# Will this change to a Trainium2 kernel pass its check?

The kernel runs 3 model parts in a row (pe, gru, lumina) on the 8 cores of one Trainium2 chip. It is written with Tile and Bass and kept as a source tree under src/, which a build step joins into one file. The check builds it, runs it in the instruction-level simulator with the race detector on, and compares the outputs with a reference. The source before the change passes.

## The change

~~~diff
--- a/src/lumina/layer.py
+++ b/src/lumina/layer.py
@@ -3,11 +3,8 @@
     for key, out, in_ in load.output_weights(k):
         k.stream.push(key, out, in_, [(k.pe, k.up_done[7])])
 def prefetch_late(k):
-    for key, pieces in load.mlp_weights(k)[:2]:
+    for key, pieces in load.mlp_weights(k):
         k.stream.pieces(key, pieces, [(k.pe, k.down_done)], 3)
-def prefetch_last(k):
-    k.x.arrived(k.sp, "nall")
-    k.stream.pieces(*load.mlp_weights(k)[2])
 class Angles:
     def __init__(self, k):
         self.batch, self.mark = enter.load_angles(k), None
--- a/src/lumina/load.py
+++ b/src/lumina/load.py
@@ -17,7 +17,7 @@
         src = rows(k, name)
         out.append((key, [(dst[:, c], src[:, c]) for c in range(src.shape[1])]))
     src = rows(k, "lumina_w_down")
-    out.append(("l_down", [(sb.l_w_down[:, :, at : at + 512], src[:, :, at : at + 512]) for at in range(0, 1536, 512)]))
+    out.append(("l_down", [(sb.l_w_down[:, c, at : at + 512], src[:, c, at : at + 512]) for c in range(src.shape[1]) for at in range(0, 1536, 512)]))
     return out
 def angles(k, batch):
     for i, name in enumerate(("lumina_cos", "lumina_sin")):
--- a/src/pe/attention.py
+++ b/src/pe/attention.py
@@ -5,7 +5,7 @@
 BANKS_NARROW, BANKS_WIDE, BANKS_FIRST = banks.of("max")[:1], banks.of("max")[1:2], banks.of("max_first")[::2]
 BANKS_SCORE, BANKS_OUT, BANKS_EARLY = banks.of("score"), banks.of("out"), banks.of("tile")
 JOBS = [(j, h) for j in range(len(CHUNKS)) for h in range(2)]
-SPARE = 9
+WAIT, SPARE = 2, 11
 EARLY = 2
 LATER = (1, 3)
 class State:
@@ -20,7 +20,7 @@
             units = second if i < EARLY else [unit for pair in zip(first, second) for unit in pair]
             self.maxes += [units[0], *([row] if row else []), *units[1:]]
             row = finish
-        self.maxes.append(row)
+        self.maxes += [lambda: None, row]
     def early(self, k, count):
         for _ in range(count):
             self.first.pop(0)()
@@ -106,7 +106,7 @@
             score(k, s, *units[i])
         if i in p.late:
             p.late[i]()
-        while maxes and len(maxes) > beside - (i + 1) * beside / (len(units) - SPARE):
+        while maxes and len(maxes) > beside - (i + 1 - WAIT) * beside / (len(units) - SPARE - WAIT):
             maxes.pop(0)()
             if not maxes:
                 last = after_maxes()
--- a/src/pe/layer.py
+++ b/src/pe/layer.py
@@ -45,8 +45,9 @@
             k.stream.push(key, out, in_)
     projected.late[1] = load_behind_projections
     def after_maxes():
-        own.append(output.Own(k, loads.own, s.narrow.read[s.narrow.count - 1]))
+        own.append(output.Own(k, loads.own, s.wide.read[s.wide.count - 1]))
         def column(j):
+            k.pe.after(*s.narrow.read[s.narrow.count - 1])
             k.mod = mod.columns(k, silu, (j,))
         calls = [*(lambda j=j: column(j) for j in range(9)), lambda: own.append(mod.keep(k, k.mod))]
         for i, call in enumerate(own[0].calls()):
--- a/src/schedule.py
+++ b/src/schedule.py
@@ -37,7 +37,6 @@
         project.seed(k, folded, (1,))
         enter.blank_rows(k)
         k.x.arrived(k.pool, "nall")
-        lumina.prefetch_last(k)
         y0.send(k, 0, 128, sb.pe_y0n[:, 0, 0:896], (k.act, wide))
         y0.send(k, 128, 32, sb.pe_y0n[0:32, 1, 0:896], (k.act, narrow))
         y1.send(k, 64, 32, sb.g_y1[0:32, 1], (k.act, last))
~~~

## Review

The change moves the l_down prefetch from prefetch_last into prefetch_late, splits it by row chunk, and alters the pacing in attention.py and after_maxes. Which lines of src/ name prefetch_late, prefetch_last, mlp_weights, l_down, down_done and stream.pieces?

~~~text
$ grep -rnE 'prefetch_late|prefetch_last|mlp_weights|l_down|l_w_down|down_done|stream\.pieces|def pieces' src
src/main.py:19:        self.up_done, self.wo_done, self.down_done, self.cols, self.mod, self.norms, self.send_free = {}, 0, 0, 0, 0, None, 0
src/pe/mlp.py:51:    k.down_done = k.pe.n
src/schedule.py:24:        g, late = gru.run(k, entry, lambda: lumina.prefetch_late(k), folded, angles.make)
src/schedule.py:40:        lumina.prefetch_last(k)
src/common/stages.py:1:STAGES = ("start", "qkv", "att", "wo", "up", "down", "gru", "gru_out", "l_in", "l_qkv", "l_att", "l_wo", "l_ff", "l_down", "end")
src/common/banks.py:52:    ("part2", (3, 4, 5, 7), "l_down", "l_down", ()),
src/common/banks.py:53:    ("sum2", (0, 6), "l_down", "l_down", ()),
src/common/banks.py:54:    ("rows2", (1, 2), "l_down", "l_down", ()),
src/common/stream.py:17:    def pieces(self, key, parts, free=(), most=LANES):
src/lumina/layer.py:5:def prefetch_late(k):
src/lumina/layer.py:6:    for key, pieces in load.mlp_weights(k)[:2]:
src/lumina/layer.py:7:        k.stream.pieces(key, pieces, [(k.pe, k.down_done)], 3)
src/lumina/layer.py:8:def prefetch_last(k):
src/lumina/layer.py:10:    k.stream.pieces(*load.mlp_weights(k)[2])
src/lumina/mlp.py:32:    k.stream.wait(k.pe, "l_down")
src/lumina/mlp.py:40:            inst = nc.tensor.matmul(ps, lhsT=sb.l_w_down[:, j, m * P : (m + 1) * P], rhs=sb.l_hid[:, j], start=(j == 0), stop=(j == HC - 1))
src/lumina/plan.py:12:    ("l_w_down", W0 + 72192, (P, 4, 1536), BF, "gru", "l_down"),
src/lumina/plan.py:38:    ("l_recv", V0, (P, 8, 384), BF, "l_in", "l_down"),
src/lumina/plan.py:54:    ("l_send", V0 + 43552, (P, 8, 12, 32), BF, "l_wo", "l_down"),
src/lumina/plan.py:55:    ("l_x2", V0 + 18432, (P, 12, 32), F32, "l_wo", "l_down"),
src/lumina/plan.py:61:    ("l_hid", V0 + 24064, (P, 4, 256), BF, "l_ff", "l_down"),
src/lumina/plan.py:63:    ("l_c2", V0 + 28160, (P, 12, 32), F32, "l_down", "l_down"),
src/lumina/plan.py:64:    ("l_y", V0 + 29696, (P, 12, 32), BF, "l_down", "end"),
src/lumina/plan.py:65:    ("l_yn", V0 + 30464, (32, 1536), BF, "l_down", "end"),
src/lumina/plan.py:73:    "k_mats", "l_mod", "l_recv", "l_x2", "l_h2all", "l_w_gate", "l_w_up", "l_w_down", "l_sg", "l_hid", "l_send", "l_c2", "l_y", "l_yn",
src/lumina/enter.py:41:    k.pool.after(k.pe, k.down_done)
src/lumina/enter.py:49:    k.pool.after(k.pe, k.down_done)
src/lumina/load.py:14:def mlp_weights(k):
src/lumina/load.py:20:    out.append(("l_down", [(sb.l_w_down[:, :, at : at + 512], src[:, :, at : at + 512]) for at in range(0, 1536, 512)]))
~~~

The grep showed l_w_down at W0 + 72192 from stage gru to l_down in lumina/plan.py line 12, read in lumina/mlp.py line 40 after a wait on key l_down at line 32. What do the stream's pieces and wait do with parts, free and most in src/common/stream.py?

~~~text
$ cat -n src/common/stream.py | sed -n '1,70p'
1	LANES = 6
2	class Stream:
3	    def __init__(self, tc, sp):
4	        self.sp = sp
5	        self.sems = [tc.alloc_semaphore(f"stream_{i}") for i in range(LANES)]
6	        self.count = 0
7	        self.at = {}
8	    def push(self, key, out, in_, free=(), most=LANES):
9	        i, lane = self.count, self.count % LANES
10	        if i >= most:
11	            self.arrived(self.sp, i - most)
12	        for line, mark in free:
13	            self.sp.after(line, mark)
14	        self.sp.e.dma_start(out=out, in_=in_).then_inc(self.sems[lane], 16)
15	        self.at[key] = i
16	        self.count += 1
17	    def pieces(self, key, parts, free=(), most=LANES):
18	        for i, (out, in_) in enumerate(parts):
19	            self.push((key, i), out, in_, free, most)
20	        self.at[key] = self.count - 1, len(parts)
21	    def each(self, loads, most, chunks, free=()):
22	        for key, out, in_ in loads:
23	            parts = [(out[:, i : i + chunks], in_[:, i : i + chunks]) for i in range(0, out.shape[1], chunks)]
24	            self.pieces(key, parts, free, most)
25	    def wait(self, line, key):
26	        last, count = self.at[key] if isinstance(self.at[key], tuple) else (self.at[key], 1)
27	        for i in range(max(last - count + 1, last - LANES + 1), last + 1):
28	            self.arrived(line, i)
29	    def arrived(self, line, i):
30	        lane, value = i % LANES, 16 * (i // LANES + 1)
31	        name = f"stream_{lane}"
32	        if line.seen.get(name, 0) < value:
33	            line.e.wait_ge(self.sems[lane], value)
34	            line.seen[name] = value
~~~

Stream.push waits on SP for load i - most and for each free mark, pieces waits per part, and wait covers at most the last six loads of its key. The grep named src/lumina/plan.py as the placement of the l_ tiles. Which tiles lie at W0 + 72192 and beside it, with what stages, and which offsets do V0 and W0 have?

~~~text
$ cat -n src/lumina/plan.py | sed -n '1,80p'
1	from src.common.names import BF, F32, P
2	from src.pe.plan import A0, W_DN
3	W0 = 68608
4	V0 = 4096
5	L0, L1 = A0, A0 + 29184 + 18048
6	ROWS = (
7	    ("l_w_qkv", W0, (P, 12, 576), BF, "down", "l_qkv"),
8	    ("l_w_o", W0 + 13824, (P, 2, 1536), BF, "down", "l_wo"),
9	    ("l_w_mod", W_DN + 32768, (P, 12, 1152), BF, "att", "wo"),
10	    ("l_w_gate", W0 + 47616, (P, 12, 512), BF, "gru", "l_ff"),
11	    ("l_w_up", W0 + 59904, (P, 12, 512), BF, "gru", "l_ff"),
12	    ("l_w_down", W0 + 72192, (P, 4, 1536), BF, "gru", "l_down"),
13	    ("l_silu", 3264, (P, 12), BF, "start", "wo"),
14	    ("l_modown", 3296, (P, 9), F32, "start", "gru"),
15	    ("l_mod", 3360, (P, 8, 9), F32, "start", "end"),
16	    ("l_g1", 3648, (P, 12), F32, "start", "end"),
17	    ("l_g2", 3712, (P, 12), F32, "start", "end"),
18	    ("l_th", 3776, (P, 12), F32, "start", "gru"),
19	    ("l_c0", 3872, (P, 12), F32, "start", "gru"),
20	    ("l_nT", L0 + 25856, (P, 6, 32), BF, "l_in", "l_in"),
21	    ("l_cx", L0 + 26240, (P, 6, 32), F32, "l_in", "l_in"),
22	    ("l_sqx", L0 + 27008, (P, 6, 32), BF, "l_in", "l_in"),
23	    ("l_rx", L0 + 27392, (P, 2, 32), F32, "l_in", "l_in"),
24	    ("l_nall", L0 + 7680, (P, 8, 6, 32), BF, "up", "l_qkv"),
25	    ("l_sh", 3936, (P, 12), BF, "start", "end"),
26	    ("l_brow", W0 + 22272, (P, 576), BF, "gru", "l_qkv"),
27	    ("l_f0", L0 + 5120, (P, 576), F32, "gru", "l_in"),
28	    ("l_f1", L0 + 10752, (P, 576), F32, "gru", "l_in"),
29	    ("l_f2", L0 + 13056, (P, 576), F32, "gru", "l_in"),
30	    ("l_f3", L0 + 15360, (P, 576), F32, "gru", "l_in"),
31	    ("l_f4", L0 + 52480, (P, 576), F32, "gru", "l_in"),
32	    ("l_f5", W0 + 19968, (P, 576), F32, "gru", "l_in"),
33	    ("l_xT", L1, (P, 12, 32), BF, "l_in", "l_wo"),
34	    ("l_angx", W0 + 84480, (P, 8, 2, 32, 2), BF, "gru", "l_in"),
35	    ("l_angn", L0 + 7424, (P, 2, 2, 32), BF, "up", "l_in"),
36	    ("l_cosT", W0 + 86784, (P, 256), BF, "gru", "l_qkv"),
37	    ("l_sinT", W0 + 87296, (P, 256), BF, "gru", "l_qkv"),
38	    ("l_recv", V0, (P, 8, 384), BF, "l_in", "l_down"),
39	    ("l_h2all", V0 + 6144, (P, 8, 12, 32), BF, "l_in", "l_ff"),
40	    ("l_sq", V0 + 18432, (P, 3, 256), BF, "l_qkv", "l_qkv"),
41	    ("l_rs", V0 + 19968, (P, 3, 256), F32, "l_qkv", "l_qkv"),
42	    ("l_ln", V0 + 23040, (P, 3, 256), F32, "l_qkv", "l_qkv"),
43	    ("l_qg", V0 + 26112, (P, 3, 256), BF, "l_qkv", "l_qkv"),
44	    ("l_t1", V0 + 27648, (P, 3, 256), BF, "l_qkv", "l_qkv"),
45	    ("l_t2", V0 + 29184, (P, 3, 256), BF, "l_qkv", "l_qkv"),
46	    ("l_qa", W_DN + 19456, (P, 3, 256), BF, "gru", "l_att"),
47	    ("l_ka", W_DN + 20992, (P, 3, 256), BF, "gru", "l_att"),
48	    ("l_va", W_DN + 22528, (P, 2, 3, 128), BF, "gru", "l_att"),
49	    ("l_PT", V0 + 35328, (P, 3, 2, 256), BF, "l_att", "l_att"),
50	    ("l_lnr", V0 + 38400, (P, 2, 256), F32, "l_att", "l_att"),
51	    ("l_rl", V0 + 40448, (P, 2, 256), F32, "l_att", "l_att"),
52	    ("l_m2", V0 + 42496, (P, 6), BF, "l_att", "l_att"),
53	    ("l_mix", V0 + 42528, (P, 2, 256), BF, "l_in", "l_wo"),
54	    ("l_send", V0 + 43552, (P, 8, 12, 32), BF, "l_wo", "l_down"),
55	    ("l_x2", V0 + 18432, (P, 12, 32), F32, "l_wo", "l_down"),
56	    ("l_x2b", V0 + 19968, (P, 12, 32), BF, "l_wo", "l_wo"),
57	    ("l_c", V0 + 20736, (P, 12, 32), F32, "l_wo", "l_wo"),
58	    ("l_sq2", V0 + 22272, (P, 12, 32), BF, "l_wo", "l_wo"),
59	    ("l_rstd", V0 + 23040, (P, 2, 32), F32, "l_wo", "l_wo"),
60	    ("l_h2", V0 + 23296, (P, 12, 32), BF, "l_wo", "l_wo"),
61	    ("l_hid", V0 + 24064, (P, 4, 256), BF, "l_ff", "l_down"),
62	    ("l_sg", V0 + 26112, (P, 2, 256), F32, "l_ff", "l_ff"),
63	    ("l_c2", V0 + 28160, (P, 12, 32), F32, "l_down", "l_down"),
64	    ("l_y", V0 + 29696, (P, 12, 32), BF, "l_down", "end"),
65	    ("l_yn", V0 + 30464, (32, 1536), BF, "l_down", "end"),
66	)
67	AFTER_TRUNK = ("l_recv", "l_h2all", "l_PT", "l_lnr", "l_rl", "l_m2", "l_send", "l_x2", "l_x2b", "l_c", "l_sq2", "l_rstd", "l_h2", "l_hid", "l_sg", "l_c2", "l_y", "l_yn", "g_yT")
68	def trunk_use(rows):
69	    return [row[0] for row in rows if row[0] not in AFTER_TRUNK]
70	HEADS_USE = ("k_mats", "k_minus", "pe_y0", "g_hT", "g_w_o", "g_b_o", "g_yT", "l_qa", "l_ka", "l_va", "l_m2", "l_PT", "l_lnr", "l_rl", "l_mix", "l_w_o", "l_send", "l_recv")
71	MIDDLE_USE = ("k_mats", "k_eps", "g_yT", "g_y1", "l_mod", "l_g2", "l_recv", "l_x2", "l_xT", "l_x2b", "l_c", "l_sq2", "l_rstd", "l_h2", "l_h2all")
72	TAIL_USE = (
73	    "k_mats", "l_mod", "l_recv", "l_x2", "l_h2all", "l_w_gate", "l_w_up", "l_w_down", "l_sg", "l_hid", "l_send", "l_c2", "l_y", "l_yn",
74	)
~~~

The plan gives l_w_down the bytes from W0 + 72192, and l_angx starts at W0 + 84480 and so lies above it. The change replaces a constant of src/pe/attention.py, adds an empty entry to the maxima and shifts their pacing. Which banks, marks and pops does src/pe/attention.py use?

~~~text
$ cat -n src/pe/attention.py | sed -n '1,80p'
1	from src.common import banks, softmax, tables
2	from src.common.names import AXIS, P
3	from src.pe.config import CHUNKS, SCALE, TILES
4	PIECES = ((0, 512), (512, 768))
5	BANKS_NARROW, BANKS_WIDE, BANKS_FIRST = banks.of("max")[:1], banks.of("max")[1:2], banks.of("max_first")[::2]
6	BANKS_SCORE, BANKS_OUT, BANKS_EARLY = banks.of("score"), banks.of("out"), banks.of("tile")
7	JOBS = [(j, h) for j in range(len(CHUNKS)) for h in range(2)]
8	SPARE = 9
9	EARLY = 2
10	LATER = (1, 3)
11	class State:
12	    def __init__(self, k):
13	        self.narrow, self.wide, self.wide_first = (softmax.Pass(slots) for slots in (BANKS_NARROW, BANKS_WIDE, BANKS_FIRST))
14	        self.score_ring, self.early_ring = softmax.Pass(BANKS_SCORE), softmax.Pass(BANKS_EARLY)
15	        self.rows, self.scored, self.weighed, self.inverse, self.divided = {}, {}, {}, {}, {}
16	        self.first, self.maxes, row = [], [], None
17	        for i, job in enumerate(JOBS):
18	            first, second, finish = max_units(k, self, job, i < EARLY)
19	            self.first += first if i < EARLY else []
20	            units = second if i < EARLY else [unit for pair in zip(first, second) for unit in pair]
21	            self.maxes += [units[0], *([row] if row else []), *units[1:]]
22	            row = finish
23	        self.maxes.append(row)
24	    def early(self, k, count):
25	        for _ in range(count):
26	            self.first.pop(0)()
27	def max_units(k, s, job, early):
28	    sb, nc = k.sb, k.nc
29	    j, h = job
30	    _, _, t0, n, _, _ = CHUNKS[j]
31	    tiles = n // P
32	    m, marks = sb.pe_m1[:, h, 0:tiles], []
33	    def unit(t, i):
34	        k0, width = PIECES[i]
35	        ring = ((s.early_ring if early else s.narrow), (s.wide if s.score_ring.count else s.wide_first))[i]
36	        softmax.max_unit(k, ring, sb.pe_qa[:, h, t0 + t * P : t0 + (t + 1) * P], sb.pe_ka[:, h], k0, width, sb.pe_m2[:, h, t, i : i + 1])
37	        if (t, i) == (tiles - 1, 1):
38	            k.dve.after(*ring.read[ring.count - 1])
39	            marks.append(k.dve.mark(nc.vector.reduce_max(out=m, in_=sb.pe_m2[:, h, 0:tiles], axis=AXIS.X)))
40	    def finish():
41	        copier = k.dve if s.score_ring.count else k.act
42	        s.rows[job] = copier, softmax.max_rows(k, m, marks[0], tiles, s.narrow, sb.pe_qa[64:65, h, t0 : t0 + n], copier)
43	    return [lambda t=t: unit(t, 0) for t in range(tiles)], [lambda t=t: unit(t, 1) for t in range(tiles)], finish
44	def units_of(job):
45	    tiles = 512 // CHUNKS[job[0]][3]
46	    return [(job, t, tiles) for t in range(0, TILES, tiles)]
47	def score(k, s, job, t, tiles):
48	    sb, (j, h) = k.sb, job
49	    _, _, t0, n, _, _ = CHUNKS[j]
50	    probs = (sb.pe_PT0, sb.pe_PT1)[h]
51	    if t == 0:
52	        k.pe.after(*s.rows[job])
53	    free = (k.pe, s.weighed.get((j - 1, h, t + tiles - 1)))
54	    keys = [sb.pe_ka[:, h, u * P : (u + 1) * P] for u in range(t, t + tiles)]
55	    s.scored[job, t] = softmax.score_unit(k, s.score_ring, sb.pe_qa[:, h, t0 : t0 + n], keys, n, SCALE, probs[:, t : t + tiles, 0:n], free)
56	def value(k, s, job, t, tiles):
57	    sb, (j, h) = k.sb, job
58	    n = CHUNKS[j][3]
59	    probs = (sb.pe_PT0, sb.pe_PT1)[h]
60	    if t == 0:
61	        k.pe.after(k.dve, s.divided.get((j - 1, h)))
62	    for u in range(t, t + tiles):
63	        s.weighed[j, h, u] = softmax.value_unit(k, sb.bank(BANKS_OUT[h])[:, 0:n], sb.pe_va[:, u, h * P : h * P + P], probs[:, u, 0:n], s.scored[job, t], u == 0, u == TILES - 1)
64	def invert(k, s, job):
65	    sb, (j, h) = k.sb, job
66	    n = CHUNKS[j][3]
67	    mine, sums = softmax.halves(h == 1)
68	    k.act.after(k.pe, s.weighed[j, h, TILES - 1])
69	    k.act.after(k.dve, s.divided.get((j - 1, h)))
70	    k.act.chain(softmax.log(k, sb.pe_ln[mine, 0:n], sb.bank(BANKS_OUT[h])[sums, 0:n]))
71	    s.inverse[job] = k.act.mark(softmax.inverse(k, sb.pe_rl[mine, 0:n], sb.pe_ln[mine, 0:n]))
72	def divide(k, s, job):
73	    sb, (j, h) = k.sb, job
74	    _, _, _, n, each, own = CHUNKS[j]
75	    mine = softmax.halves(h == 1)[0]
76	    src = sb.bank(BANKS_OUT[h])[mine, 0:n].rearrange("p (c w) -> p c w", w=each)
77	    rec = sb.pe_rl[mine, 0:n].rearrange("p (c w) -> p c w", w=each)
78	    k.dve.after(k.act, s.inverse[job])
79	    s.divided[job] = k.dve.mark(k.nc.vector.tensor_mul(sb.pe_mix[mine, :, own : own + each], src, rec))
80	    if h == 1:
~~~

Those lines did not show run in attention.py, which starts past line 80; after_maxes builds output.Own and nine mod columns. How do run and its pacing loop drive maxes, late and after_maxes?

~~~text
$ cat -n src/pe/attention.py | sed -n '78,135p'
78	    k.dve.after(k.act, s.inverse[job])
79	    s.divided[job] = k.dve.mark(k.nc.vector.tensor_mul(sb.pe_mix[mine, :, own : own + each], src, rec))
80	    if h == 1:
81	        k.pool.after(k.dve, s.divided[job])
82	        k.x.scatter(f"mix{j}", sb.pe_mixall[:, :, own : own + each], sb.pe_mix[:, :, own : own + each])
83	def begin(k, p, n):
84	    for which in range(2):
85	        p.turns[0, which].hold(k.pe)
86	    k.pe.after(k.pool, p.blank)
87	    k.pe.after(k.act, n.copied[TILES - 1])
88	    return State(k)
89	def run(k, p, s, after_maxes):
90	    for i in (1, 2):
91	        p.turns[i, 1].hold(k.pe)
92	    for which in range(2):
93	        k.pe.after(k.act, p.raw[2, which])
94	    k.pe.after(*s.early_ring.read[s.early_ring.count - 1])
95	    tables.use(k, tables.ATTENTION)
96	    maxes = s.maxes
97	    units = [unit for job in JOBS for unit in units_of(job)]
98	    later, last = {}, []
99	    for call in p.beside:
100	        maxes.pop(0)()
101	        call()
102	    k.pe.after(*s.wide_first.read[s.wide_first.count - 1])
103	    beside = len(maxes)
104	    for i in range(len(units) + 2 + LATER[-1]):
105	        if i < len(units):
106	            score(k, s, *units[i])
107	        if i in p.late:
108	            p.late[i]()
109	        while maxes and len(maxes) > beside - (i + 1) * beside / (len(units) - SPARE):
110	            maxes.pop(0)()
111	            if not maxes:
112	                last = after_maxes()
113	        if last:
114	            last.pop(0)()
115	        if 2 <= i < len(units) + 2:
116	            job, t, tiles = units[i - 2]
117	            k.pe.after(k.dve, p.values[2])
118	            value(k, s, job, t, tiles)
119	            if t + tiles == TILES:
120	                later[i + LATER[0]] = lambda job=job: invert(k, s, job)
121	                later[i + LATER[1]] = lambda job=job: divide(k, s, job)
122	        if i in later:
123	            later[i]()
124	    return s
~~~

src/pe/attention.py has narrow and wide rings built on banks.of("max"). Which banks do max, max_first, mod, own and the other names hold, and in which stages are they live?

~~~text
$ cat -n src/common/banks.py | sed -n '1,80p'
1	from src.common.stages import STAGES
2	ROWS = (
3	    ("tile", (0, 1), "start", "qkv", ()),
4	    ("q", (2,), "start", "qkv", ()),
5	    ("k", (3,), "start", "qkv", ()),
6	    ("pair", (4, 5), "start", "qkv", ()),
7	    ("v", (6,), "start", "qkv", ()),
8	    ("spare", (7,), "start", "qkv", ()),
9	    ("max", (0, 1, 2), "att", "att", ()),
10	    ("max_first", (1, 2, 3, 4), "att", "att", ("max",)),
11	    ("score", (3, 4, 5), "att", "att", ("max_first",)),
12	    ("out", (6, 7), "att", "att", ()),
13	    ("own", (1, 2), "att", "att", ("max", "max_first")),
14	    ("mod", (0,), "att", "att", ("max",)),
15	    ("wo", (0, 1, 2, 3), "wo", "wo", ()),
16	    ("norm_b", (0, 1), "wo", "wo", ("wo",)),
17	    ("wo_b", (6,), "wo", "wo", ()),
18	    ("norm", (4, 5), "wo", "wo", ()),
19	    ("warm_wo", (3,), "wo", "wo", ("wo",)),
20	    ("up", (0, 1, 2, 3, 6, 7, 4, 5), "up", "up", ()),
21	    ("down", (0, 1, 2, 3), "down", "down", ()),
22	    ("rows0", (4, 7), "gru_out", "gru_out", ()),
23	    ("gate_rx", (0, 1), "gru", "gru", ()),
24	    ("gate_z", (2, 3), "gru", "gru", ()),
25	    ("gate_h", (4,), "gru", "gru", ()),
26	    ("state", (5, 6), "down", "gru", ()),
27	    ("warm_gru", (7,), "gru", "gru", ()),
28	    ("shift", (7, 3), "gru", "gru", ("gate_z", "warm_gru")),
29	    ("angles", (1,), "gru", "gru", ("gate_rx",)),
30	    ("late", (1, 3), "gru", "gru_out", ("gate_rx", "gate_z", "shift", "angles")),
31	    ("norm_x", (0, 2), "gru_out", "l_in", ()),
32	    ("rows1_late", (5,), "gru_out", "l_in", ()),
33	    ("down_last", (5,), "l_in", "l_in", ("rows1_late",)),
34	    ("warm_in", (3,), "l_in", "l_in", ()),
35	    ("pack", (0, 1, 2), "l_qkv", "l_qkv", ()),
36	    ("mean", (3, 4), "l_qkv", "l_qkv", ()),
37	    ("rows0_last", (5,), "l_qkv", "l_qkv", ()),
38	    ("l_v", (6, 7), "l_qkv", "l_qkv", ()),
39	    ("l_score", (0, 1, 2), "l_att", "l_att", ()),
40	    ("l_max", (3, 4, 5), "l_att", "l_att", ()),
41	    ("l_out", (3, 4, 5), "l_att", "l_att", ("l_max",)),
42	    ("l_row", (6, 7), "l_att", "l_att", ()),
43	    ("warm_att", (7,), "l_att", "l_att", ("l_row",)),
44	    ("early", (7,), "l_att", "l_att", ("l_row", "warm_att")),
45	    ("part", (0, 1, 2, 6), "l_wo", "l_wo", ()),
46	    ("sum", (7, 0), "l_wo", "l_wo", ("part",)),
47	    ("rows1_early", (2,), "l_wo", "l_wo", ("part",)),
48	    ("l_norm", (3, 4), "l_wo", "l_wo", ()),
49	    ("warm_wo2", (5,), "l_wo", "l_wo", ()),
50	    ("gate", (0, 2), "l_ff", "l_ff", ()),
51	    ("gated", (1, 6), "l_ff", "l_ff", ()),
52	    ("part2", (3, 4, 5, 7), "l_down", "l_down", ()),
53	    ("sum2", (0, 6), "l_down", "l_down", ()),
54	    ("rows2", (1, 2), "l_down", "l_down", ()),
55	)
56	def checked(rows):
57	    stage, table = STAGES.index, {}
58	    for i, (name, banks, first, last, _) in enumerate(rows):
59	        for other, others, a, b, _ in rows[:i]:
60	            meet = stage(first) <= stage(b) and stage(a) <= stage(last) and set(banks) & set(others)
61	            assert not meet or other in rows[i][4], (other, name)
62	        table[name] = banks
63	    return table
64	TABLE = checked(ROWS)
65	def of(name):
66	    banks = TABLE[name]
67	    return banks[0] if len(banks) == 1 else banks
~~~

The one slot of narrow is bank 0, and the one slot of wide starts at bank 1, for pieces of 768 columns. Which marks do the passes keep, and which engine reads each bank?

~~~text
$ cat -n src/common/softmax.py | sed -n '1,60p'
1	from src.common.names import ACT, AXIS, P
2	class Pass:
3	    def __init__(self, banks):
4	        self.banks, self.count, self.written, self.read = banks, 0, {}, {}
5	    def take(self, k):
6	        u = self.count
7	        self.count += 1
8	        if u >= len(self.banks):
9	            k.pe.after(*self.read[u - len(self.banks)])
10	        return u, self.banks[u % len(self.banks)]
11	def max_unit(k, ring, q, keys, k0, n, out):
12	    nc = k.nc
13	    u, bank = ring.take(k)
14	    ps = k.sb.bank(bank, -(-n // 512))
15	    for at in range(0, n, 512):
16	        m = min(512, n - at)
17	        inst = nc.tensor.matmul(ps[:, at : at + m], lhsT=q, rhs=keys[:, k0 + at : k0 + at + m], start=True, stop=True)
18	    ring.written[u] = k.pe.mark(inst)
19	    k.dve.after(k.pe, ring.written[u])
20	    ring.read[u] = (k.dve, k.dve.mark(nc.vector.reduce_max(out=out, in_=ps[:, 0:n], axis=AXIS.X)))
21	def max_rows(k, m, mark, count, ring, q_row, copier):
22	    nc = k.nc
23	    u, bank = ring.take(k)
24	    ps = k.sb.bank(bank)[64:65, 0 : count * P]
25	    k.pe.after(k.dve, mark)
26	    for i in range(count):
27	        inst = nc.tensor.matmul(ps[:, i * P : (i + 1) * P], lhsT=m[:, i : i + 1], rhs=k.sb.k_minus[:, :], start=True, stop=True)
28	    ring.written[u] = k.pe.mark(inst)
29	    copier.after(k.pe, ring.written[u])
30	    copy = nc.scalar.copy if copier is k.act else nc.vector.tensor_copy
31	    ring.read[u] = (copier, copier.mark(copy(q_row, ps)))
32	    return ring.read[u][1]
33	def score_unit(k, ring, q, keys, n, scale, probs, probs_free):
34	    nc = k.nc
35	    u, bank = ring.take(k)
36	    ps = k.sb.bank(bank)[:, 0 : len(keys) * n].rearrange("p (t n) -> p t n", n=n)
37	    for t, tile in enumerate(keys):
38	        inst = nc.tensor.matmul(ps[:, t], lhsT=tile, rhs=q, start=True, stop=True)
39	    ring.written[u] = k.pe.mark(inst)
40	    k.act.after(k.pe, ring.written[u])
41	    k.act.after(*probs_free)
42	    ring.read[u] = (k.act, k.act.mark(nc.scalar.activation(out=probs, in_=ps, func=ACT.Exp, scale=scale)))
43	    return ring.read[u][1]
44	def value_unit(k, out, values, probs, probs_mark, first, last):
45	    k.pe.after(k.act, probs_mark)
46	    return k.pe.mark(k.nc.tensor.matmul(out, lhsT=values, rhs=probs, start=first, stop=last))
47	def halves(odd):
48	    return (slice(64, 128), slice(0, 64)) if odd else (slice(0, 64), slice(64, 128))
49	def log(k, out, sums):
50	    return k.nc.scalar.activation(out=out, in_=sums, func=ACT.Ln)
51	def inverse(k, out, logs):
52	    return k.nc.scalar.activation(out=out, in_=logs, func=ACT.Exp, scale=-1.0)
~~~

The change gives output.Own the wide marks in place of the narrow ones and adds a PE wait before each mod column; own is on banks 1 and 2, beside mod on bank 0. Which waits does Own of src/pe/output.py use and what do its calls write?

~~~text
$ cat -n src/pe/output.py | sed -n '1,60p'
1	from src.common import banks, consts, norm, vectors
2	from src.common.names import ALU, P
3	from src.pe.config import EPS, KC, OWN, WIDTH
4	BANKS, BANK_B, BANKS_OWN, BANKS_NORM, BANKS_NORM_B = (banks.of(name) for name in ("wo", "wo_b", "own", "norm", "norm_b"))
5	A, B = slice(0, P), slice(P, OWN)
6	class Own:
7	    def __init__(self, k, batch, free):
8	        self.k = k
9	        batch.done(k.pe)
10	        k.pe.after(*free)
11	    def calls(self):
12	        return [lambda i=i: self.quarter(i) for i in range(4)]
13	    def quarter(self, i):
14	        k, nc, sb, half = self.k, self.k.nc, self.k.sb, i // 2
15	        ps = sb.bank_bf(BANKS_OWN[half])[:, 0 : 4 * OWN].rearrange("p (k t) -> p k t", k=4)
16	        for c in (2 * i, 2 * i + 1):
17	            nc.tensor.transpose(ps[:, c % 4, 0:P], sb.pe_xo[:, 0, c * P : (c + 1) * P], sb.k_ident[:, :])
18	            inst = nc.tensor.transpose(ps[:, c % 4, P:OWN], sb.pe_xo[:, 1, c * P : (c + 1) * P], sb.k_ident[:, 0:32])
19	        if i % 2:
20	            k.dve.after(k.pe, k.pe.mark(inst))
21	            k.dve.after(k.pool, k.cols)
22	            rows = slice(4 * half, 4 * half + 4)
23	            bias = sb.v_bols[:, rows].unsqueeze(2).broadcast_to([P, 4, OWN])
24	            self.mark = k.dve.mark(nc.vector.tensor_tensor(out=sb.pe_x2e[:, rows], in0=ps, in1=bias, op=ALU.add))
25	def first_tokens(k, x_mark):
26	    nc, sb = k.nc, k.sb
27	    for j in range(2):
28	        k.x.arrived(k.pe, f"mix{j}")
29	    for i in range(2):
30	        k.stream.wait(k.pe, f"w_o{i}")
31	    k.pe.after(k.dve, x_mark)
32	    k.dve.after(k.dve, x_mark)
33	    read, parts = {}, []
34	    for m in range(KC):
35	        ps = sb.bank(BANKS[m % 4])[:, 0:P]
36	        k.pe.after(k.dve, read.get(m - 4))
37	        for r in range(KC):
38	            inst = nc.tensor.matmul(ps, lhsT=sb.w_o[:, r, m * P : (m + 1) * P], rhs=sb.pe_mixall[:, r, A], start=(r == 0), stop=(r == KC - 1))
39	        k.dve.after(k.pe, k.pe.mark(inst))
40	        x = sb.pe_x2e[:, m, A]
41	        read[m] = k.dve.mark(nc.vector.scalar_tensor_tensor(out=x, in0=ps, scalar=vectors.col(k, "pe_ls_a", m), in1=x, op0=ALU.mult, op1=ALU.add))
42	        k.act.after(k.dve, read[m])
43	        parts.append((sb.pe_x2b[:, m, A], k.act, k.act.mark(nc.scalar.copy(sb.pe_x2b[:, m, A], x))))
44	    return read[KC - 1], parts
45	def last_tokens(k):
46	    nc, sb = k.nc, k.sb
47	    k.x.arrived(k.pe, "mix2")
48	    n = OWN - P
49	    ps = sb.bank(BANK_B)[:, 0 : KC * n].rearrange("p (m t) -> p m t", t=n)
50	    for m in range(KC):
51	        for r in range(KC):
52	            w = sb.w_o[:, r, m * P : (m + 1) * P]
53	            inst = nc.tensor.matmul(ps[:, m], lhsT=w, rhs=sb.pe_mixall[:, r, B], start=m + r == 0, stop=r == KC - 1, skip_group_check=True)
54	    k.wo_done = k.pe.mark(inst)
55	    k.dve.after(k.pe, k.wo_done)
56	    x, t, scale = sb.pe_x2e[:, :, B], sb.pe_cb[:, :, :], vectors.col(k, "pe_ls_a", 0, KC).unsqueeze(2).broadcast_to([P, KC, n])
57	    k.dve.chain(nc.vector.tensor_mul(t, ps, scale))
58	    mark = k.dve.mark(nc.vector.tensor_add(x, t, x))
59	    k.act.after(k.dve, mark)
60	    return mark, (k.act, k.act.mark(nc.scalar.copy(sb.pe_x2b[:, :, B], x)))
~~~

W0 is 68608 and l_w_down covers 72192 to 84480 above it; attention.py takes CHUNKS and TILES from src/pe/config.py. Which constants does src/pe/config.py set, and which rows of src/pe/plan.py up to line 31 are placed against W_DN or A0?

~~~text
$ grep -rnE '^[A-Z_0-9, ]+ = |W0|W_DN|A0 \+|, A0' src
src/main.py:10:EIGHT = ("core_a", "core_b", "hbm")
src/pe/first.py:5:IDLE = {0: 10, 1: 3, 2: 3, 3: 3}
src/pe/config.py:2:TOKENS, WIDTH, HIDDEN = 1280, 1024, 4096
src/pe/config.py:3:KC = WIDTH // P
src/pe/config.py:4:TILES = TOKENS // P
src/pe/config.py:5:OWN = TOKENS // CORES
src/pe/config.py:6:EPS = 1e-5
src/pe/config.py:7:SCALE = 0.125
src/pe/config.py:8:CHUNKS = ((0, 4, 0, 512, 64, 0), (4, 4, 512, 512, 64, 64), (8, 2, 1024, 256, 32, 128))
src/pe/output.py:4:BANKS, BANK_B, BANKS_OWN, BANKS_NORM, BANKS_NORM_B = (banks.of(name) for name in ("wo", "wo_b", "own", "norm", "norm_b"))
src/pe/output.py:5:A, B = slice(0, P), slice(P, OWN)
src/pe/mlp.py:5:HC = HIDDEN // P
src/pe/mlp.py:6:BANKS, BANKS_DOWN, BANK_LAST = banks.of("up"), banks.of("down"), banks.of("down_last")
src/pe/project.py:4:BANK_Q, BANK_K, BANKS_TURN, BANK_V, BANK_SPARE = (banks.of(n) for n in ("q", "k", "pair", "v", "spare"))
src/pe/plan.py:2:W_QKV, W_O, W_UP, W_DN, A0 = 4096, 10240, 26624, 92160, 157696
src/pe/plan.py:3:X_TILES = W_DN + 45056
src/pe/plan.py:4:DN_HEAD, DN_COLS = 12, 7 * P
src/pe/plan.py:5:ROWS = (
src/pe/plan.py:9:    ("w_dn_last", W_DN, (P, 32, P), BF, "start", "l_in"),
src/pe/plan.py:10:    ("w_dn", W_DN + 8192, (P, DN_HEAD, DN_COLS), BF, "start", "down"),
src/pe/plan.py:11:    ("w_dn_tail", W_DN + 8192 + DN_HEAD * 2 * DN_COLS, (P, 32 - DN_HEAD, DN_COLS), BF, "up", "down"),
src/pe/plan.py:13:    ("pe_hT", A0, (P, 8, 1280), BF, "start", "qkv"),
src/pe/plan.py:14:    ("pe_hn", W_DN + 32768, (P, 4, 1024), BF, "start", "qkv"),
src/pe/plan.py:15:    ("pe_qb", A0 + 20736, (P, 2, 2, 512), BF, "start", "qkv"),
src/pe/plan.py:16:    ("pe_t1", A0 + 26624, (P, 2, 512), BF, "start", "qkv"),
src/pe/plan.py:17:    ("pe_t2", W_DN + 40960, (P, 2, 512), BF, "start", "qkv"),
src/pe/plan.py:18:    ("pe_cvb", A0 + 28672, (P, P), F32, "start", "qkv"),
src/pe/plan.py:19:    ("pe_qa", A0 + 29184, (P, 2, 1280), BF, "start", "att"),
src/pe/plan.py:20:    ("pe_ka", A0 + 34304, (P, 2, 1280), BF, "start", "att"),
src/pe/plan.py:21:    ("pe_va", A0 + 39424, (P, 10, 256), BF, "start", "att"),
src/pe/plan.py:22:    ("pe_cosT", A0 + 44544, (P, 1280), BF, "start", "qkv"),
src/pe/plan.py:23:    ("pe_sinT", A0 + 47104, (P, 1280), BF, "start", "qkv"),
src/pe/plan.py:24:    ("pe_mixall", A0 + 49664, (P, 8, 160), BF, "start", "wo"),
src/pe/plan.py:25:    ("v_bqkv", A0 + 53504, (1, 3, P), BF, "start", "qkv"),
src/pe/plan.py:26:    ("pe_angn", A0 + 52224, (P, 2, 10, 32), BF, "start", "qkv"),
src/pe/plan.py:27:    ("pe_angx", W_DN + 43008, (P, 8, 2, 32, 2), BF, "start", "qkv"),
src/pe/plan.py:28:    ("pe_PT0", A0, (P, 10, 512), BF, "att", "att"),
src/pe/plan.py:29:    ("pe_PT1", A0 + 10240, (P, 10, 512), BF, "att", "att"),
src/pe/plan.py:30:    ("pe_m2", A0 + 20480, (P, 2, 4, 2), F32, "att", "att"),
src/pe/plan.py:31:    ("pe_m1", A0 + 20608, (P, 2, 4), BF, "att", "att"),
(155 lines in all)
~~~

l_w_down spans 140800 to 153088 (68608 + 72192, plus 4 x 1536 x 2), and w_dn_tail spans 121856 to 157696. PE marks down_done at src/pe/mlp.py line 51, and w_dn_tail lies under l_w_down. Does every read of w_dn_tail precede that mark?

~~~text
$ cat -n src/pe/mlp.py | sed -n '1,80p'
1	from src.common import banks, vectors
2	from src.common.names import ACT, ALU, P
3	from src.pe.config import HIDDEN, KC, OWN
4	from src.pe.plan import DN_HEAD
5	HC = HIDDEN // P
6	BANKS, BANKS_DOWN, BANK_LAST = banks.of("up"), banks.of("down"), banks.of("down_last")
7	def up(k, ready):
8	    nc, sb = k.nc, k.sb
9	    act = {}
10	    for line, mark in ready:
11	        k.pe.after(line, mark)
12	    for j in range(HC):
13	        ps = sb.bank(BANKS[j % 8])[:, 0:OWN]
14	        if j % 4 == 0:
15	            k.stream.wait(k.pe, f"w_up{j // 4}")
16	        k.pe.after(k.act, act.get(j - 8))
17	        for c in range(KC):
18	            inst = nc.tensor.matmul(ps, lhsT=sb.w_up[:, j // 4, c, (j % 4) * P : (j % 4 + 1) * P], rhs=sb.pe_h2[:, c], start=(c == 0), stop=(c == KC - 1))
19	        k.act.after(k.pe, k.pe.mark(inst))
20	        act[j] = k.act.mark(nc.scalar.activation(out=sb.pe_hid[:, j], in_=ps, func=ACT.Gelu_apprx_tanh, bias=vectors.col(k, "pe_b_up", j), scale=1.0))
21	        if j % 4 == 3:
22	            k.up_done[j // 4] = k.pe.n
23	    bias = sb.v_bdls[:, :].unsqueeze(2).broadcast_to([P, KC, OWN])
24	    k.dve.after(*ready[-1])
25	    k.x2_moved = k.dve.mark(nc.vector.tensor_tensor(out=sb.pe_x2[:, :, :], in0=sb.pe_x2e[:, :, :], in1=bias, op=ALU.add))
26	    return act, k.x2_moved
27	def output_chunk(k, y, m, ps, mark):
28	    k.dve.after(k.pe, mark)
29	    y[m] = k.dve.mark(
30	        k.nc.vector.scalar_tensor_tensor(
31	            out=k.sb.pe_y0[:, m], in0=ps, scalar=vectors.col(k, "pe_ls_m", m), in1=k.sb.pe_x2[:, m], op0=ALU.mult, op1=ALU.add
32	        )
33	    )
34	def down(k, act, x2_mark, follow):
35	    nc, sb = k.nc, k.sb
36	    y = {}
37	    k.dve.after(k.dve, x2_mark)
38	    for m in range(KC - 1):
39	        ps = sb.bank(BANKS_DOWN[m % 4])[:, 0:OWN]
40	        k.pe.after(k.act, act[24 + m % 4])
41	        k.pe.after(k.dve, y.get(m - 4))
42	        for j in range(HC):
43	            if m == 0:
44	                k.pe.after(k.act, act[j])
45	                if j % 4 == 0:
46	                    k.stream.wait(k.pe, f"w_dn{j // 4}")
47	            w = sb.w_dn[:, j] if j < DN_HEAD else sb.w_dn_tail[:, j - DN_HEAD]
48	            inst = nc.tensor.matmul(ps, lhsT=w[:, m * P : (m + 1) * P], rhs=sb.pe_hid[:, j], start=(j == 0), stop=(j == HC - 1))
49	        output_chunk(k, y, m, ps, k.pe.mark(inst))
50	        follow(m, y[m])
51	    k.down_done = k.pe.n
52	    return y
53	def last_product(k):
54	    ps = k.sb.bank(BANK_LAST)[:, 0:OWN]
55	    k.stream.wait(k.pe, "w_dn_last")
56	    for j in range(HC):
57	        inst = k.nc.tensor.matmul(ps, lhsT=k.sb.w_dn_last[:, j], rhs=k.sb.pe_hid[:, j], start=(j == 0), stop=(j == HC - 1))
58	    return ps, k.pe.mark(inst)
59	class RowsOf:
60	    def __init__(self, k, y, banks):
61	        self.k, self.y = k, y
62	        self.a, self.b = k.sb.bank_bf(banks[0]), k.sb.bank_bf(banks[1])[0:32]
63	    def turn(self, chunks):
64	        k, sb = self.k, self.k.sb
65	        for m in chunks:
66	            k.pe.after(k.dve, self.y[m])
67	            k.nc.tensor.transpose(self.a[:, m * P : (m + 1) * P], sb.pe_y0[:, m, 0:P], sb.k_ident[:, :])
68	            inst = k.nc.tensor.transpose(self.b[:, m * P : (m + 1) * P], sb.pe_y0[:, m, P:OWN], sb.k_ident[:, :])
69	        self.turned = k.pe.mark(inst)
70	    def copy(self, cols):
71	        k, sb = self.k, self.k.sb
72	        k.act.after(k.pe, self.turned)
73	        wide = k.act.mark(k.nc.scalar.copy(sb.pe_y0n[:, 0, cols], self.a[:, cols]))
74	        return wide, k.act.mark(k.nc.scalar.copy(sb.pe_y0n[0:32, 1, cols], self.b[:, cols]))
75	def last_rows(k, y, bank):
76	    nc, sb, m = k.nc, k.sb, KC - 1
77	    a, b, cols = sb.bank_bf(bank)[:, 0:P], sb.bank_bf(bank)[0:32, P : 2 * P], slice(m * P, (m + 1) * P)
78	    k.pe.after(k.dve, y[m])
79	    nc.tensor.transpose(a, sb.pe_y0[:, m, 0:P], sb.k_ident[:, :])
80	    k.act.after(k.pe, k.pe.mark(nc.tensor.transpose(b, sb.pe_y0[:, m, P:OWN], sb.k_ident[:, :])))
~~~

The wide grep stopped at 40 lines; down_done follows the last w_dn_tail read. Which rows of src/pe/plan.py past line 31 lie in 140800 to 153088 in the gru stage or later?

~~~text
$ cat -n src/pe/plan.py | sed -n '1,70p'
1	from src.common.names import BF, F32, P
2	W_QKV, W_O, W_UP, W_DN, A0 = 4096, 10240, 26624, 92160, 157696
3	X_TILES = W_DN + 45056
4	DN_HEAD, DN_COLS = 12, 7 * P
5	ROWS = (
6	    ("w_qkv", W_QKV, (P, 3, 8, P), BF, "start", "qkv"),
7	    ("w_o", W_O, (P, 8, 1024), BF, "start", "wo"),
8	    ("w_up", W_UP, (P, 8, 8, 512), BF, "start", "up"),
9	    ("w_dn_last", W_DN, (P, 32, P), BF, "start", "l_in"),
10	    ("w_dn", W_DN + 8192, (P, DN_HEAD, DN_COLS), BF, "start", "down"),
11	    ("w_dn_tail", W_DN + 8192 + DN_HEAD * 2 * DN_COLS, (P, 32 - DN_HEAD, DN_COLS), BF, "up", "down"),
12	    ("pe_x", X_TILES, (P, 10, 1024), BF, "start", "qkv"),
13	    ("pe_hT", A0, (P, 8, 1280), BF, "start", "qkv"),
14	    ("pe_hn", W_DN + 32768, (P, 4, 1024), BF, "start", "qkv"),
15	    ("pe_qb", A0 + 20736, (P, 2, 2, 512), BF, "start", "qkv"),
16	    ("pe_t1", A0 + 26624, (P, 2, 512), BF, "start", "qkv"),
17	    ("pe_t2", W_DN + 40960, (P, 2, 512), BF, "start", "qkv"),
18	    ("pe_cvb", A0 + 28672, (P, P), F32, "start", "qkv"),
19	    ("pe_qa", A0 + 29184, (P, 2, 1280), BF, "start", "att"),
20	    ("pe_ka", A0 + 34304, (P, 2, 1280), BF, "start", "att"),
21	    ("pe_va", A0 + 39424, (P, 10, 256), BF, "start", "att"),
22	    ("pe_cosT", A0 + 44544, (P, 1280), BF, "start", "qkv"),
23	    ("pe_sinT", A0 + 47104, (P, 1280), BF, "start", "qkv"),
24	    ("pe_mixall", A0 + 49664, (P, 8, 160), BF, "start", "wo"),
25	    ("v_bqkv", A0 + 53504, (1, 3, P), BF, "start", "qkv"),
26	    ("pe_angn", A0 + 52224, (P, 2, 10, 32), BF, "start", "qkv"),
27	    ("pe_angx", W_DN + 43008, (P, 8, 2, 32, 2), BF, "start", "qkv"),
28	    ("pe_PT0", A0, (P, 10, 512), BF, "att", "att"),
29	    ("pe_PT1", A0 + 10240, (P, 10, 512), BF, "att", "att"),
30	    ("pe_m2", A0 + 20480, (P, 2, 4, 2), F32, "att", "att"),
31	    ("pe_m1", A0 + 20608, (P, 2, 4), BF, "att", "att"),
32	    ("pe_ln", A0 + 20672, (P, 512), F32, "att", "att"),
33	    ("pe_rl", A0 + 22720, (P, 512), F32, "att", "att"),
34	    ("pe_mix", A0 + 24768, (P, 8, 160), BF, "att", "wo"),
35	    ("pe_xo", A0 + 44544, (P, 2, 1024), BF, "att", "att"),
36	    ("pe_x2e", W_QKV, (P, 8, 160), F32, "att", "up"),
37	    ("pe_x2", A0, (P, 8, 160), F32, "up", "l_in"),
38	    ("pe_x2b", A0 + 5120, (P, 8, 160), BF, "wo", "wo"),
39	    ("pe_c", A0 + 7680, (P, 8, 128), F32, "wo", "wo"),
40	    ("pe_cb", A0 + 11776, (P, 8, 32), F32, "wo", "wo"),
41	    ("pe_sq", A0 + 12800, (P, 8, 160), BF, "wo", "wo"),
42	    ("pe_h2", A0 + 15360, (P, 8, 160), BF, "wo", "up"),
43	    ("pe_rstd", A0 + 17920, (P, 2, 160), F32, "wo", "wo"),
44	    ("pe_hid", A0 + 29184, (P, 32, 160), BF, "up", "l_in"),
45	    ("pe_y0", A0 + 19200, (P, 8, 160), BF, "down", "l_att"),
46	    ("pe_y0n", A0 + 21760, (P, 2, 1024), BF, "down", "l_qkv"),
47	)
~~~

Those lines showed w_dn_tail as the one pe row over l_w_down past the att stage, ended by down_done. The pacing of attention.py lines 97 to 113 also depends on how many calls p.beside holds; p.late runs calls in the same loop. Which lines set beside and late?

~~~text
$ grep -rnE 'beside|late\b|\.values|\.early\(|begin\(' src/pe
src/pe/first.py:42:        project.values(self.k, self.p, i, CHUNKS[i], self.marks[i], self.fold.bias)
src/pe/first.py:111:    s = attention.begin(k, f.p, f.n)
src/pe/first.py:112:    s.early(k, 2)
src/pe/first.py:118:    s.early(k, 2)
src/pe/first.py:119:    f.values(0)
src/pe/first.py:123:    s.early(k, 1)
src/pe/first.py:125:    s.early(k, 1)
src/pe/first.py:127:    s.early(k, 2)
src/pe/first.py:129:    f.values(1)
src/pe/first.py:140:    p.beside = (none, none, none, value_product, none, lambda: f.values(2))
src/pe/first.py:141:    p.late = {0: queries}
src/pe/layer.py:13:        self.early, self.late, self.consts, self.qkv = (Batch(tc, n) for n in ("early", "late", "consts", "qkv"))
src/pe/layer.py:23:    vectors.load_late(k, loads.late)
src/pe/layer.py:34:    k.cols = vectors.turn(k, loads.late, project.BANK_SPARE)
src/pe/layer.py:46:    projected.late[1] = load_behind_projections
src/pe/project.py:35:        self.raw, self.angled, self.turns, self.values = {}, {}, {}, {}
src/pe/project.py:50:    k.pe.after(k.dve, s.values.get(i - 1))
src/pe/project.py:84:    s.values[i] = k.dve.mark(inst)
src/pe/attention.py:83:def begin(k, p, n):
src/pe/attention.py:99:    for call in p.beside:
src/pe/attention.py:103:    beside = len(maxes)
src/pe/attention.py:107:        if i in p.late:
src/pe/attention.py:108:            p.late[i]()
src/pe/attention.py:109:        while maxes and len(maxes) > beside - (i + 1) * beside / (len(units) - SPARE):
src/pe/attention.py:117:            k.pe.after(k.dve, p.values[2])
~~~

p.beside has six calls and p.late 0 is queries. lumina/mlp.py waits for l_down at line 32 before line 40 reads l_w_down. One point is only likely: the simulator's handling of DMA lanes.

## Verdict

1. The change moves l_down into prefetch_late without the nall wait, as 12 pieces, and re-paces the maxima.
2. Bytes: l_w_down is 140800 to 153088. Over it lie l_w_mod (ends 152576), pe_x and w_dn_tail; l_angx begins at 153088. The last w_dn_tail read precedes down_done (pe/mlp.py 48 to 51), and each piece waits for it.
3. Lanes: stream.py 27 to 28 waits for the last six pieces; lane counts are cumulative, so the first six are covered. lumina/mlp.py 32 waits before line 40.
4. Bank 1: Own waits for the last wide reduce, its last reader. Bank 0: each column waits for the last narrow read.
5. Pacing: p.beside has six calls, so 39 - 6 = 33 entries remain. The finishes of jobs 0 to 3 stand at indices 5, 10, 19 and 28; before units 0, 10, 20 and 30 there are 6, 14, 23 and 31 pops. The last pop is at i = 37, where the bound is 33 - 36 x 33 / 37, below 1; the first of the fourteen calls runs in that same turn, so they end at i = 50, below 55.
6. Engine order: the waits name marks issued earlier, so no cycle appears.
7. The heaviest risk is the lost nall wait; no tile read in the lumina and pe plans over those bytes depends on it. Likely passes.

Forecast: passes.

## The check

~~~text
tile_stack_pe_gru_lumina.py: 47 modules, 2191 lines
Relative error of output 0 in the simulator: 2.944e-03
Relative error of output 1 in the simulator: 4.073e-03
Relative error of output 2 in the simulator: 4.555e-03
1 passed
~~~

## What the pass rests on

The run confirmed the answer: one pass and three output errors of at most 4.555e-03. The wait that the change adds at the mod columns of src/pe/layer.py now guards bank 0, since Own now names the wide mark in place of the narrow one. Does the kernel still pass without that wait?

The added PE wait keeps mod column 0 off bank 0 until DVE has copied the last row out of it: max_rows reads partition 64, columns 0 to 255, and column 0 writes all partitions of that bank. Of the two ring marks Own now names the one of the last wide reduce, which DVE runs before that copy. No DVE mark later than the copy is waited on by PE in the lines read between the last finish and column 0, so without the wait the write and the read are likely unordered and the race detector should name a RaceCondition.

~~~diff
--- a/src/pe/layer.py
+++ b/src/pe/layer.py
@@ -47,7 +47,6 @@
     def after_maxes():
         own.append(output.Own(k, loads.own, s.wide.read[s.wide.count - 1]))
         def column(j):
-            k.pe.after(*s.narrow.read[s.narrow.count - 1])
             k.mod = mod.columns(k, silu, (j,))
         calls = [*(lambda j=j: column(j) for j in range(9)), lambda: own.append(mod.keep(k, k.mod))]
         for i, call in enumerate(own[0].calls()):
~~~

Data race: the race detector likely raises RaceCondition on PSUM bank 0, between the mod column matmul on PE and the DVE copy of the last max_rows.

~~~text
tile_stack_pe_gru_lumina.py: 47 modules, 2190 lines
E   concourse.bass_interp.WorkerRaceCondition: Worker process crashed during simulation: 1 (exit code 1), 2 (exit code 1), 3 (exit code 1), 4 (exit code 1), 5 (exit code 1), 6 (exit code 1), 7 (exit code 1), 8 (exit code 1)
E   Worker 1 raised bass_rust.PsumBankConflict: PSUM bank conflict (core 0): PE WRITE(psum_banks) and the earlier DVE READ(psum_banks) both use PSUM bank 0, partitions 64-95, and nothing orders them: the earlier instruction is DVE instruction #124 and engine PE is only synchronized with DVE instructions through #123. Two engines may not access one 2048-byte PSUM bank within the same 32-partition quadrant at the same time, reads included and whether or not their bytes overlap (here partitions 64-64 on DVE and 0-127 on PE): the bank is one single-ported RAM per partition and the hardware does not arbitrate. On trn2 the NEFF runs to completion and NRT reports TRAINIUM_NC_ERROR_TYPE_PSUM_COLLISION (NRT_EXEC_COMPLETED_WITH_ERR, code 1004), a colliding read can return corrupted data and a colliding Activation or DVE write is mostly dropped; measured for every pairing of a PE write, an Activation read or write and a DVE read or write in one block, clean across quadrants and across banks. Order the two with a semaphore wait, or put them on different banks. (neuron-cc's scheduler fences such 
E   Prior Instruction I-1350 : DVE TensorCopy wait:S[line_pe]>=152 out=[dt.bfloat16@timed_kernel/pe_qa_130_set+166144:[[2560, 1], [1, 256]]] in=[dt.float32@psum_banks_set+262144:[[4096, 1], [1, 256]]]  update:S[line_dve]++1 layer=timed_kernel
E   Current Instruction I-1365 :  PE Matmult wait:S[stream_4]>=32 out=[dt.float32@psum_banks_set:[[4096, 128], [1, 1]]] in=[dt.bfloat16@timed_kernel/l_silu_183_set:[[12, 128], [1, 1]], dt.bfloat16@timed_kernel/l_w_mod_179_set:[[13824, 128], [1, 128]]] start_tensor_calc=True stop_tensor_calc=False tile_size=(128, 128) tile_position=(0, 0)  layer=timed_kernel
E   Prior READ AP: PhysicalAccessPattern(ap=[[4096, 1], [1, 256]], offset=262144, dtype=dt.float32, dynamic_ap_info=None, memref='psum_banks', memsetref='psum_banks_set', shape_register=None, bass_ap=None)
E   Current WRITE AP: PhysicalAccessPattern(ap=[[4096, 128], [1, 1]], offset=0, dtype=dt.float32, dynamic_ap_info=None, memref='psum_banks', memsetref='psum_banks_set', shape_register=None, bass_ap=None)
E   Prior Instruction Traceback:
E     File "test_sim_stack_pe_gru_lumina.py", line 1161, in test_tile_stack_pe_gru_lumina
E       _rtest()
E     File "test_sim_stack_pe_gru_lumina.py", line 867, in test_tile_stack_pe_gru_lumina
E       _ret = tile_stack_pe_gru_lumina_kernel(tc, ins, outs)
E     File "src/main.py:36, in tile_stack_pe_gru_lumina_kernel
E       schedule__run(k)
E     File "src/schedule.py:15, in schedule__run
E       schedule__stages(k)
E     File "src/schedule.py:21, in schedule__stages
E       y, last_product, entry, angles = pe_layer__run(k)
E     File "src/pe/layer.py:55, in pe_layer__run
E       pe_attention__run(k, projected, s, after_maxes)
E     File "src/pe/attention.py:110, in pe_attention__run
E       maxes.pop(0)()
E     File "src/pe/attention.py:42, in finish
E       s.rows[job] = copier, common_softmax__max_rows(k, m, marks[0], tiles, s.narrow, sb.pe_qa[64:65, h, t0 : t0 + n], copier)
E     File "src/common/softmax.py:31, in common_softmax__max_rows
E       ring.read[u] = (copier, copier.mark(copy(q_row, ps)))
E   Current Instruction Traceback:
E     File "test_sim_stack_pe_gru_lumina.py", line 1161, in test_tile_stack_pe_gru_lumina
E       _rtest()
E     File "test_sim_stack_pe_gru_lumina.py", line 867, in test_tile_stack_pe_gru_lumina
E       _ret = tile_stack_pe_gru_lumina_kernel(tc, ins, outs)
E     File "src/main.py:36, in tile_stack_pe_gru_lumina_kernel
E       schedule__run(k)
E     File "src/schedule.py:15, in schedule__run
E       schedule__stages(k)
E     File "src/schedule.py:21, in schedule__stages
E       y, last_product, entry, angles = pe_layer__run(k)
E     File "src/pe/layer.py:55, in pe_layer__run
E       pe_attention__run(k, projected, s, after_maxes)
E     File "src/pe/attention.py:114, in pe_attention__run
E       last.pop(0)()
...
E       inst = lumina_mod__chunk(k, j, silu)
E     File "src/lumina/mod.py:23, in lumina_mod__chunk
E       inst = nc.tensor.matmul(sb.bank(lumina_mod__BANK)[:, j : j + 1], lhsT=sb.l_w_mod[:, c, j * common_names__P : (j + 1) * common_names__P], rhs=sb.l_silu[:, c : c + 1], start=(c == 0), stop=(c == lumina_config__KC - 1))
E   (The other workers' errors are in this exception's `raised`, and on stderr.)
1 failed
~~~

## Why

In src/pe/layer.py the change hands output.Own the mark of the last wide reduce and puts the wait for the last narrow read into column, ahead of mod.columns. That narrow read is the DVE copy of the final max_rows row out of PSUM bank 0, the bank that mod column 0 writes. With the wait the check passed. With that one line removed, worker 1 raised PsumBankConflict on bank 0: PE was synchronized with DVE only through #123, and the copy was #124. The runs do not isolate the other parts of the change, such as the dropped nall wait or the new pacing.

Here mod column 0 held where Own (before the change) or column (after it) had PE wait for the last narrow read's mark, and failed where neither did.

Read before the verdict: src/common/stream.py:1-70, src/lumina/plan.py:1-80, src/pe/attention.py:1-80, src/pe/attention.py:78-135, src/common/banks.py:1-80, src/common/softmax.py:1-60, src/pe/output.py:1-60, src/pe/mlp.py:1-80, src/pe/plan.py:1-70.
